# Will this change to a Trainium2 kernel pass its check?

The kernel runs 3 model parts in a row (switch, bloom560, glmedge) on the 8 cores of one Trainium2 chip. It is written with Tile and Bass and kept as a source tree under src/, which a build step joins into one file. The check builds it, runs it in the instruction-level simulator with the race detector on, and compares the outputs with a reference. The source before the change passes.

## The change

~~~diff
--- a/src/bloom560/outproj.py
+++ b/src/bloom560/outproj.py
@@ -3,6 +3,7 @@
 from src.common.kernel import ACTF, ALU
 from src.common.warm import warm
 HALVES = ((0, 512), (512, 1024))
+PARTS = ((0, 512), (512, 768), (768, 1024))
 def row_bias(k, i, lo, start=False):
     return k.nc.tensor.matmul(k.a.ps[:, lo : lo + 512], k.a.ones[0:1, :], k.a.brow2[0:1, i, lo : lo + 512], start=start, stop=False, skip_group_check=True)
 def begin(k):
@@ -14,19 +15,19 @@
 def project(k):
     nc, a = k.nc, k.a
     ticks = []
-    for lo, hi in HALVES:
+    for lo, hi in PARTS:
         for r in range(8):
             last = nc.tensor.matmul(a.ps[:, lo:hi], a.got2[:, r, :], a.wo2[:, r, lo:hi], start=False, stop=r == 7, skip_group_check=True)
         ticks.append(k.pe(last))
     return ticks
 def norm(k, ticks):
     nc, a, pe, v, s, dve, act = k.nc, k.a, k.pe, k.nc.vector, k.nc.scalar, k.dve, k.act
-    warm(k, 3, 12)
-    for i, (lo, hi) in enumerate(HALVES):
+    warm(k, 3, 8)
+    for i, (lo, hi) in enumerate(PARTS):
         pe.wait(v, ticks[i])
         last = v.bn_stats(out=a.st2[:, i, :], in_=a.ps[:, lo:hi])
     dve.wait(v, dve(last))
-    dve.wait(s, dve(v.bn_aggr(out=a.mv2[:], in_=a.st2[:, 0:2, :])))
+    dve.wait(s, dve(v.bn_aggr(out=a.mv2[:], in_=a.st2[:, 0:3, :])))
     act.wait(s, act(s.activation(a.mv2[:, 1:2], a.mv2[:, 1:2], ACTF.Ln, bias=EPS)))
     rstd = act(s.activation(a.mv2[:, 1:2], a.mv2[:, 1:2], ACTF.Exp, scale=-0.5))
     act.wait(v, rstd)
@@ -37,16 +38,16 @@
     dve.wait(nc.tensor, first)
     act.wait(nc.tensor, second)
     ready = {}
-    for odd, bank, eng in ((0, 2, v), (1, 7, s)):
-        zt = a.bank(bank, dtype=BF)
-        for t in range(odd, KT, 2):
-            last = nc.tensor.transpose(zt[:, 64 * (t - odd) : 64 * (t - odd) + 128], a.z3[:, t::KT], a.ident[:])
+    for tiles, bank, eng in (((1, 4, 7), 7, s), ((0, 2, 3, 5, 6), 2, v)):
+        zt = a.bank(bank, dtype=BF).rearrange("p (i t) -> p i t", t=128)
+        for i, t in enumerate(tiles):
+            last = nc.tensor.transpose(zt[:, i, :], a.z3[:, t::KT], a.ident[:])
         pe.wait(eng, pe(last))
-        for t in range(odd, KT, 2):
-            tile, out, g, b = zt[:, 64 * (t - odd) : 64 * (t - odd) + 128], a.h3t[:, t, :], a.gm2f[:, t : t + 1], a.bm2f[:, t : t + 1]
-            if odd:
-                ready[t] = act, act(s.activation(out, tile, ACTF.Identity, bias=b, scale=g))
+        for i, t in enumerate(tiles):
+            out, g, b = a.h3t[:, t, :], a.gm2f[:, t : t + 1], a.bm2f[:, t : t + 1]
+            if eng is s:
+                ready[t] = act, act(s.activation(out, zt[:, i, :], ACTF.Identity, bias=b, scale=g))
             else:
-                ready[t] = dve, dve(v.tensor_scalar(out, tile, g, b, op0=ALU.mult, op1=ALU.add))
+                ready[t] = dve, dve(v.tensor_scalar(out, zt[:, i, :], g, b, op0=ALU.mult, op1=ALU.add))
     return ready
 
--- a/src/bloom560/sections.py
+++ b/src/bloom560/sections.py
@@ -54,7 +54,7 @@
         outproj.begin(k)
         warm(k, 2, 7)
         ticks = outproj.project(k)
-        k.pe.wait(nc.sync, ticks[1])
+        k.pe.wait(nc.sync, ticks[-1])
         loaded = glm_load.load_gate_up(k) | {"g": gain}
         ready = outproj.norm(k, ticks)
         glm_front.own_rows(k)
--- a/src/common/kernel.py
+++ b/src/common/kernel.py
@@ -13,8 +13,9 @@
         self.act, self.dve = Counter(tc, "act", nc.scalar), Counter(tc, "dve", nc.vector)
         self.pid = nc.vector.partition_id()
         self.half = self.pid % 2
+        self.half_t = nc.tensor.partition_id() % 2
     def find_half(self):
-        self.half_t, self.half_s = self.nc.tensor.partition_id() % 2, self.nc.scalar.partition_id() % 2
+        self.half_s = self.nc.scalar.partition_id() % 2
     def find_index(self):
         self.pid_sp = self.nc.sync.partition_id()
         self.half_sp = self.pid_sp % 2
--- a/src/common/warm.py
+++ b/src/common/warm.py
@@ -3,13 +3,14 @@
     out = k.a.bank(bank) if isinstance(bank, int) else bank
     for _ in range(n):
         k.nc.tensor.matmul(out, k.a.zeros[:, 0:128], k.a.zeros[:], start=True, stop=True)
-def touch(k, pe="", act="", dve="", bank=7):
+def touch(k, pe="", act="", dve="", bank=7, spare=6):
     nc, column = k.nc, k.a.first_column
     for name in pe.split():
         nc.tensor.matmul(k.a.bank(bank)[0:1, 0:1], column(name), k.a.zeros[:, 0:1], start=True, stop=True)
-    for names, eng, c in ((act, nc.scalar, k.act), (dve, nc.vector, k.dve)):
-        for name in names.split():
-            last = eng.activation(column(name), k.a.zeros[:, 0:1], ACTF.Copy) if eng is nc.scalar else eng.memset(column(name), 0.0)
-        if names:
-            c.wait(eng, c(last))
+    for names, eng, c, row in ((act, nc.scalar, k.act, 0), (dve, nc.vector, k.dve, 32)):
+        cells = [column(name) for name in names.split()] + [k.a.bank(spare)[row : row + 1, 0:1]]
+        for cell in cells:
+            rows = slice(0, 128) if cell.shape[0] == 128 else slice(row, row + 1)
+            last = eng.activation(cell, k.a.zeros[rows, 0:1], ACTF.Copy) if eng is nc.scalar else eng.memset(cell, 0.0)
+        c.wait(eng, c(last))
 
--- a/src/glmedge/sections.py
+++ b/src/glmedge/sections.py
@@ -9,7 +9,7 @@
         dve="ps gate3 hid3 part3",
     ):
         k.nc.scalar.preload_act_table_set("silu_and_others")
-        touch(k, pe="w3g own3 y1b", act="x4 gate3 part3")
+        touch(k, pe="w3g own3 y1b", act="x4 gate3 part3", spare=4)
         mlp.residual(k)
         warm(k, 3, 11)
         turned = mlp.turn(k)
@@ -18,7 +18,7 @@
         mlp.down(k, mlp.gate_up(k, turned))
 def finish(k):
     with section(k, "glm_sum", pe="ps same16 parts3 zeros", act="ps zeros y2b", dve="ps y2b"):
-        touch(k, pe="same16", act="y2b")
+        touch(k, pe="same16", act="y2b", spare=4)
         warm(k, 3, 12)
         k.pe.wait(k.nc.sync, mlp.add_up(k))
 
--- a/src/switch/sections.py
+++ b/src/switch/sections.py
@@ -16,10 +16,10 @@
         pool=constants.ALL + " gx2 bx2 wext2 v1 mix1",
     ):
         nc.scalar.preload_act_table_set(LN_EXP)
+        k.find_half()
         first = constants.begin(k)
         k.pool.wait(nc.tensor, first)
-        warm(k, 3, 14)
-        k.find_half()
+        warm(k, 3, 10)
         got_x = front.load_x(k, 0)
         got_c = columns.direct(k, a.ga1, "switch_g_a", 6)
         got_w = qkv.load_w(k, (qkv.K,))
@@ -106,7 +106,7 @@
         outproj.begin(k)
         rest(k, "mix1")
         bloom_load.load_up(k, (0, 1))
-        touch(k, pe="wo1", act="sent", dve="h1", bank=6)
+        touch(k, pe="wo1", act="sent", dve="h1", bank=6, spare=5)
         ticks = outproj.project(k)
         outproj.select(k, ticks)
         finished(k, k.act, "sent")
~~~

## Review

Nothing has been printed yet beyond the change itself, which alters touch, the PSUM banks in outproj.norm, st2 and half_t. What do the lines in common show about bank, first_column and touch?

~~~text
$ grep -rnE 'touch\(|\.bank\(|def bank|first_column|find_half|half_t|half_s\b' src/common
src/common/warm.py:3:    out = k.a.bank(bank) if isinstance(bank, int) else bank
src/common/warm.py:6:def touch(k, pe="", act="", dve="", bank=7):
src/common/warm.py:7:    nc, column = k.nc, k.a.first_column
src/common/warm.py:9:        nc.tensor.matmul(k.a.bank(bank)[0:1, 0:1], column(name), k.a.zeros[:, 0:1], start=True, stop=True)
src/common/arena.py:26:    def first_column(self, name):
src/common/arena.py:31:    def bank(self, b, n=1, dtype=F32):
src/common/stream.py:23:    k.stream.load(getattr(k.a, name), k.a.first_column(name)[0:1, :], k.ins["bloom560_b_o"][0:1].unsqueeze(0))
src/common/softmax.py:31:        out = k.a.bank(2 * (u % 2), 2)
src/common/softmax.py:41:            out=self.s[:, u % 2, 0:n], in0=k.a.bank(2 * (u % 2), 2)[:, 0:n], in1=self.bias(head, tile, n), scale=-1.0, scalar=3.0e38,
src/common/softmax.py:59:                last = nc.tensor.transpose(k.a.bank(bank, dtype=BF)[:, 128 * (j - lo) : 128 * (j - lo) + 128], self.weights(self.p[:, u % 2, :], j), k.a.ident[:])
src/common/softmax.py:69:            self.t["copy", u, i] = c, c(copy(self.pt[:, u % 2, 128 * lo : 128 * hi], k.a.bank(bank, dtype=BF)[:, 0 : 128 * (hi - lo)]))
src/common/softmax.py:76:        out, v, n = k.a.bank(bank)[:, 128 * place : 128 * place + 65], self.v[:].rearrange("p j h e -> p j (h e)"), self.units[u][2] // 128
src/common/softmax.py:87:        out = k.a.bank(self.mixed(first)[0]).rearrange("p (u e) -> p u e", u=4)[:, at, :]
src/common/softmax.py:94:        turned = k.a.bank(self.mixed(first)[0], dtype=BF)[0:64, 0:512]
src/common/kernel.py:16:    def find_half(self):
src/common/kernel.py:17:        self.half_t, self.half_s = self.nc.tensor.partition_id() % 2, self.nc.scalar.partition_id() % 2
~~~

The common grep pointed to src/common/arena.py lines 26 and 31 for first_column and bank. How do those functions slice memory, and where is ps placed?

~~~text
$ cat -n src/common/arena.py | sed -n '1,80p'
1	from concourse import mybir
2	BF, F32, I32 = mybir.dt.bfloat16, mybir.dt.float32, mybir.dt.int32
3	SIZE = {BF: 2, F32: 4, I32: 4}
4	BYTES = 210_944
5	W0 = 0
6	WD2, WU2, WO2, WQ2 = 0, 65_536, 131_072, 147_456
7	A0 = 158_208
8	C0 = 206_848
9	def nbytes(free, dtype):
10	    n = SIZE[dtype]
11	    for x in free:
12	        n *= x
13	    return n
14	class Arena:
15	    def __init__(self, tc, *plans):
16	        nc = tc.nc
17	        nc.alloc_sbuf_tensor("arena", [128, BYTES], mybir.dt.uint8)
18	        base = nc.sbuf_base - BYTES
19	        self.plan = {}
20	        for plan in plans:
21	            for name, (offset, free, dtype) in plan.items():
22	                assert name not in self.plan and offset % 32 == 0 and offset + nbytes(free, dtype) <= BYTES, name
23	                self.plan[name] = (offset, free, dtype)
24	                setattr(self, name, nc.alloc_sbuf_tensor_at(name, [128, *free], dtype, offset=base + offset))
25	        self.ps = nc.alloc_psum_tensor("ps", [128, 4096], F32)
26	    def first_column(self, name):
27	        column = getattr(self, name)[:]
28	        while len(column.shape) > 2:
29	            column = column[:, 0]
30	        return column[:, 0:1]
31	    def bank(self, b, n=1, dtype=F32):
32	        view = self.ps[:, 512 * b : 512 * (b + n)]
33	        return view if dtype == F32 else view.bitcast(dtype)
34	def stack(base, *items, end=BYTES):
35	    plan, at = {}, base
36	    for name, free, dtype in items:
37	        plan[name] = (at, free, dtype)
38	        at += -(-nbytes(free, dtype) // 32) * 32
39	    assert at <= end, (items[-1][0], at, end)
40	    return plan
~~~

Where in src are st2, gm2f, bm2f, z3, h3t and mv2 named, so that their sizes and users can be seen?

~~~text
$ grep -rnE '\bst2\b|\bgm2f\b|\bbm2f\b|\bz3\b|\bh3t\b|\bmv2\b' src
src/bloom560/sections.py:15:        act="ps zeros y0b mv2 z2t",
src/bloom560/sections.py:16:        dve="y0b st2 mv2 z2 qa2 qb2 v2",
src/bloom560/sections.py:46:        pe="ps zeros ones brow2 ident y0b got2 wo2 z3 h3t hid2 y1b " + " ".join(f"wd2_{i}" for i in range(8)),
src/bloom560/sections.py:47:        act="ps zeros mv2 shift2 z3 h3t gm2f bm2f hid2 cols r3",
src/bloom560/sections.py:51:        touch(k, pe="wo2 wu2_0 wu2_3 wu2_6 wu2_2 wu2_7 wd2_0 wd2_1", act="hid2", dve="z3 h3t")
src/bloom560/sections.py:71:        finished(k, k.dve, *"ps st2 mv2 shift2 z3 h3t gm2f bm2f junk3 r3 strip3 w3g z4".split())
src/bloom560/mlp.py:17:                last = nc.tensor.matmul(bank[:, 128 * (m % 4) : 128 * (m % 4) + 128], w[:, 128 * m : 128 * m + 128], a.h3t[:, t, :], start=t == 0, stop=t == KT - 1)
src/bloom560/front.py:9:    one = dve(v.bn_stats(out=a.st2[:, 0, :], in_=a.y0b[:, 0:256]))
src/bloom560/front.py:11:    v.bn_stats(out=a.st2[:, 1, :], in_=a.y0b[:, 256:768])
src/bloom560/front.py:13:    dve.wait(v, dve(v.tensor_copy(a.st2[:, 2, :], a.st2[:, 0, :])))
src/bloom560/front.py:14:    dve.wait(s, dve(v.bn_aggr(out=a.mv2[:], in_=a.st2[:, 0:3, :])))
src/bloom560/front.py:15:    act.wait(s, act(s.activation(a.mv2[:, 1:2], a.mv2[:, 1:2], ACTF.Ln, bias=EPS)))
src/bloom560/front.py:16:    act.wait(v, act(s.activation(a.mv2[:, 1:2], a.mv2[:, 1:2], ACTF.Exp, scale=-0.5)))
src/bloom560/front.py:17:    dve.wait(nc.tensor, dve(v.tensor_scalar(a.z2[:], a.y0b[:], a.mv2[:, 0:1], a.mv2[:, 1:2], op0=ALU.subtract, op1=ALU.mult)))
src/bloom560/plan.py:16:    **stack(A0 + 22_016, ("hid2", [32, 128], BF), ("h3t", [8, 128], BF), ("z3", [1024], BF)),
src/bloom560/plan.py:21:        ("gm2", [8], BF), ("bm2", [8], BF), ("gm2f", [8], F32), ("bm2f", [8], F32), ("negm2", [16], F32), ("rec2", [8], F32), ("bias2", [4], F32), ("st2", [4, 6], F32), ("mv2", [2], F32), ("shift2", [1], F32), end=A0 + 48_160,
src/bloom560/outproj.py:27:        last = v.bn_stats(out=a.st2[:, i, :], in_=a.ps[:, lo:hi])
src/bloom560/outproj.py:29:    dve.wait(s, dve(v.bn_aggr(out=a.mv2[:], in_=a.st2[:, 0:2, :])))
src/bloom560/outproj.py:30:    act.wait(s, act(s.activation(a.mv2[:, 1:2], a.mv2[:, 1:2], ACTF.Ln, bias=EPS)))
src/bloom560/outproj.py:31:    rstd = act(s.activation(a.mv2[:, 1:2], a.mv2[:, 1:2], ACTF.Exp, scale=-0.5))
src/bloom560/outproj.py:33:    shift = dve(v.scalar_tensor_tensor(a.shift2[:], a.mv2[:, 0:1], -1.0, a.mv2[:, 1:2], op0=ALU.mult, op1=ALU.mult))
src/bloom560/outproj.py:34:    first = dve(v.tensor_scalar(a.z3[:, 0:512], a.ps[:, 0:512], a.mv2[:, 0:1], a.mv2[:, 1:2], op0=ALU.subtract, op1=ALU.mult))
src/bloom560/outproj.py:36:    second = act(s.activation(a.z3[:, 512:1024], a.ps[:, 512:1024], ACTF.Identity, bias=a.shift2[:], scale=a.mv2[:, 1:2]))
src/bloom560/outproj.py:43:            last = nc.tensor.transpose(zt[:, 64 * (t - odd) : 64 * (t - odd) + 128], a.z3[:, t::KT], a.ident[:])
src/bloom560/outproj.py:46:            tile, out, g, b = zt[:, 64 * (t - odd) : 64 * (t - odd) + 128], a.h3t[:, t, :], a.gm2f[:, t : t + 1], a.bm2f[:, t : t + 1]
src/bloom560/prepare.py:29:    for f, b in ((a.ga2f, a.ga2), (a.gx2f, a.gx2), (a.gm2f, a.gm2)):
src/bloom560/prepare.py:31:    cast = dve(v.tensor_copy(a.bm2f[:], a.bm2[:]))
src/switch/sections.py:121:        dve="ps gm1f hc relu1 hid1 eo back alibi2 slope2 ga2 gx2 gm2 bm2 ga2f gx2f gm2f bm2f wqkv2 wext2",
~~~

The changed outproj file is known only from the hunks. What do its begin function and the middle of norm read and wait for, in the version before the change?

~~~text
$ cat -n src/bloom560/outproj.py | sed -n '1,60p'
1	from src.bloom560.config import EPS, KT
2	from src.common.arena import BF
3	from src.common.kernel import ACTF, ALU
4	from src.common.warm import warm
5	HALVES = ((0, 512), (512, 1024))
6	def row_bias(k, i, lo, start=False):
7	    return k.nc.tensor.matmul(k.a.ps[:, lo : lo + 512], k.a.ones[0:1, :], k.a.brow2[0:1, i, lo : lo + 512], start=start, stop=False, skip_group_check=True)
8	def begin(k):
9	    nc, a = k.nc, k.a
10	    for lo, _ in HALVES:
11	        row_bias(k, 0, lo, start=True)
12	    for lo, hi, at in ((0, 512, 0), (512, 768, 512), (768, 1024, 0)):
13	        nc.tensor.matmul(a.ps[:, lo:hi], a.ident[:], a.y0b[:, at : at + hi - lo], start=False, stop=False, skip_group_check=True)
14	def project(k):
15	    nc, a = k.nc, k.a
16	    ticks = []
17	    for lo, hi in HALVES:
18	        for r in range(8):
19	            last = nc.tensor.matmul(a.ps[:, lo:hi], a.got2[:, r, :], a.wo2[:, r, lo:hi], start=False, stop=r == 7, skip_group_check=True)
20	        ticks.append(k.pe(last))
21	    return ticks
22	def norm(k, ticks):
23	    nc, a, pe, v, s, dve, act = k.nc, k.a, k.pe, k.nc.vector, k.nc.scalar, k.dve, k.act
24	    warm(k, 3, 12)
25	    for i, (lo, hi) in enumerate(HALVES):
26	        pe.wait(v, ticks[i])
27	        last = v.bn_stats(out=a.st2[:, i, :], in_=a.ps[:, lo:hi])
28	    dve.wait(v, dve(last))
29	    dve.wait(s, dve(v.bn_aggr(out=a.mv2[:], in_=a.st2[:, 0:2, :])))
30	    act.wait(s, act(s.activation(a.mv2[:, 1:2], a.mv2[:, 1:2], ACTF.Ln, bias=EPS)))
31	    rstd = act(s.activation(a.mv2[:, 1:2], a.mv2[:, 1:2], ACTF.Exp, scale=-0.5))
32	    act.wait(v, rstd)
33	    shift = dve(v.scalar_tensor_tensor(a.shift2[:], a.mv2[:, 0:1], -1.0, a.mv2[:, 1:2], op0=ALU.mult, op1=ALU.mult))
34	    first = dve(v.tensor_scalar(a.z3[:, 0:512], a.ps[:, 0:512], a.mv2[:, 0:1], a.mv2[:, 1:2], op0=ALU.subtract, op1=ALU.mult))
35	    dve.wait(s, shift)
36	    second = act(s.activation(a.z3[:, 512:1024], a.ps[:, 512:1024], ACTF.Identity, bias=a.shift2[:], scale=a.mv2[:, 1:2]))
37	    dve.wait(nc.tensor, first)
38	    act.wait(nc.tensor, second)
39	    ready = {}
40	    for odd, bank, eng in ((0, 2, v), (1, 7, s)):
41	        zt = a.bank(bank, dtype=BF)
42	        for t in range(odd, KT, 2):
43	            last = nc.tensor.transpose(zt[:, 64 * (t - odd) : 64 * (t - odd) + 128], a.z3[:, t::KT], a.ident[:])
44	        pe.wait(eng, pe(last))
45	        for t in range(odd, KT, 2):
46	            tile, out, g, b = zt[:, 64 * (t - odd) : 64 * (t - odd) + 128], a.h3t[:, t, :], a.gm2f[:, t : t + 1], a.bm2f[:, t : t + 1]
47	            if odd:
48	                ready[t] = act, act(s.activation(out, tile, ACTF.Identity, bias=b, scale=g))
49	            else:
50	                ready[t] = dve, dve(v.tensor_scalar(out, tile, g, b, op0=ALU.mult, op1=ALU.add))
51	    return ready
~~~

The changed touch in switch_dispatch follows outproj.begin and writes bank 5 rows 0 and 32, column 0, from ScalarE and VectorE. Which banks do begin, project and select of src/switch/outproj.py hold, and who waits?

~~~text
$ cat -n src/switch/outproj.py | sed -n '1,60p'
1	from src.common.arena import BF
2	from src.common.kernel import ACTF, ALU
3	from src.common.norm import mean_square
4	from src.common.warm import warm
5	from src.switch.config import D, EPS
6	WIDE = ((0, 512), (512, 768))
7	def begin(k):
8	    for lo, hi in WIDE:
9	        k.nc.tensor.matmul(k.a.ps[:, lo:hi], k.a.ident[:], k.a.xo[:, lo:hi], start=True, stop=False)
10	def project(k):
11	    nc, a = k.nc, k.a
12	    ticks = []
13	    for lo, hi in WIDE:
14	        for r in range(8):
15	            last = nc.tensor.matmul(a.ps[:, lo:hi], a.got1[:, r, :], a.wo1[:, r, lo:hi], start=False, stop=r == 7)
16	        ticks.append(k.pe(last))
17	    return ticks
18	def select(k, ticks):
19	    nc, a, pe, act, dve = k.nc, k.a, k.pe, k.act, k.dve
20	    v, s = nc.vector, nc.scalar
21	    pe.wait(s, ticks[0])
22	    squared = act(mean_square(nc, s, a.junk_s[:, 0:512], a.ps[:, 0:512], D, a.rr[:, 0:1]))
23	    act.wait(v, squared)
24	    cast = [dve(v.tensor_copy(a.h1[:, 0:512], a.ps[:, 0:512]))]
25	    pe.wait(v, ticks[1])
26	    cast.append(dve(v.tensor_copy(a.h1[:, 512:D], a.ps[:, 512:D])))
27	    dve.wait(s, cast[1])
28	    act.wait(v, act(mean_square(nc, s, a.junk_s[:, 512:D], a.ps[:, 512:D], D, a.rr[:, 1:2])))
29	    dve.wait(s, dve(v.tensor_scalar(a.rr[:, 0:1], a.rr[:, 0:1], a.rr[:, 1:2], EPS, op0=ALU.add, op1=ALU.add)))
30	    act.wait(s, act(s.activation(a.rr[:, 0:1], a.rr[:, 0:1], ACTF.Ln)))
31	    rstd = act(s.activation(a.rr[:, 0:1], a.rr[:, 0:1], ACTF.Exp, scale=-0.5))
32	    for (lo, hi), tick in zip(WIDE, cast):
33	        dve.wait(nc.tensor, tick)
34	        for h in range(2):
35	            last = nc.tensor.matmul(a.ps[:, 1024 * (h + 1) + lo : 1024 * (h + 1) + hi], a.sel[:, h, :], a.h1[:, lo:hi], start=True, stop=True)
36	    pe(last)
37	    act.wait(v, rstd)
38	    dve.wait(v, dve(v.tensor_copy(a.rhl[:, 0:1], a.rr[:, 0:1])))
39	    dve.wait(nc.tensor, dve(v.tensor_tensor(a.rhl[:, 1:2], a.rr[:, 0:1], a.rhl[:, 0:1], op=ALU.subtract)))
40	    for h in range(2):
41	        last = nc.tensor.matmul(a.bank(6)[:, 2 * h : 2 * h + 2], a.sel[:, h, :], a.rhl[:], start=True, stop=True)
42	    pe.wait(v, pe(last))
43	    copied = dve(v.tensor_copy(a.rr[:, 2:6], a.bank(6)[:, 0:4]))
44	    dve.wait(v, copied)
45	    dve.wait(nc.tensor, copied)
46	    warm(k, 6, 9)
47	    terms = a.rr[:, 2:6].rearrange("p (h t) -> p h t", t=2)
48	    scaled = dve(v.tensor_tensor(a.rr[:, 6:8], terms[:, :, 0], terms[:, :, 1], op=ALU.add))
49	    for eng, c, h in ((s, act, 0), (v, dve, 1)):
50	        dve.wait(eng, scaled)
51	        rows, scale = a.ps[:, 1024 * (h + 1) : 1024 * (h + 1) + D], a.rr[:, 6 + h : 7 + h]
52	        c(s.activation(a.sent[:, h, :], rows, ACTF.Copy, scale=scale) if eng is s else v.tensor_scalar_mul(a.sent[:, h, :], rows, scale))
~~~

The glmedge sections take spare bank 4 in the changed touch. What do its sections declare, and what stands around both touch calls?

~~~text
$ cat -n src/glmedge/sections.py | sed -n '1,40p'
1	from src.common.order import section
2	from src.common.warm import touch, warm
3	from src.glmedge import mlp
4	def feed(k):
5	    with section(
6	        k, "glm_mlp",
7	        pe="ps w3g w3u x4n x4 own3 y1b hid3 wd3 zeros ident",
8	        act="ps zeros gate3 part3 x4",
9	        dve="ps gate3 hid3 part3",
10	    ):
11	        k.nc.scalar.preload_act_table_set("silu_and_others")
12	        touch(k, pe="w3g own3 y1b", act="x4 gate3 part3")
13	        mlp.residual(k)
14	        warm(k, 3, 11)
15	        turned = mlp.turn(k)
16	        k.pe.wait(k.nc.sync, k.pe.n)
17	        warm(k, 3, 3)
18	        mlp.down(k, mlp.gate_up(k, turned))
19	def finish(k):
20	    with section(k, "glm_sum", pe="ps same16 parts3 zeros", act="ps zeros y2b", dve="ps y2b"):
21	        touch(k, pe="same16", act="y2b")
22	        warm(k, 3, 12)
23	        k.pe.wait(k.nc.sync, mlp.add_up(k))
~~~

The glmedge sections call mlp.residual, turn, gate_up, down and add_up after the touches. Which PSUM columns do these functions write and read, and which waits stand before each?

~~~text
$ cat -n src/glmedge/mlp.py | sed -n '1,80p'
1	from src.common.arena import BF
2	from src.common.kernel import ACTF, ALU
3	from src.glmedge.config import FT, KT
4	BANKS = (0, 1, 2, 7)
5	def fold(k, loaded, name, tiles):
6	    a, v, dve = k.a, k.nc.vector, k.dve
7	    if "g" in loaded:
8	        for ticket in loaded.pop("g"):
9	            v.wait_ge(*ticket)
10	        dve.wait(v, dve(v.tensor_copy(a.g3f[:], a.g3[:])))
11	    for ticket in loaded.pop(name, ()):
12	        v.wait_ge(*ticket)
13	    w = a.w3g if name == "gate" else a.w3u
14	    for t in tiles:
15	        last = v.tensor_scalar_mul(w[:, 0, t, :], w[:, 0, t, :], a.g3f[:, 0, t : t + 1])
16	    dve.wait(v, dve(last))
17	    for t in tiles:
18	        last = v.scalar_tensor_tensor(w[:, 0, t, :], w[:, 1, t, :], a.g3f[:, 1, t : t + 1], w[:, 0, t, :], op0=ALU.mult, op1=ALU.add)
19	    dve(last)
20	def turn(k):
21	    nc, a, act = k.nc, k.a, k.act
22	    ticks = []
23	    for half, bank in enumerate((5, 6)):
24	        out = a.bank(bank, dtype=BF)[:, 0:512]
25	        for t in range(4):
26	            last = nc.tensor.transpose(out[:, 128 * t : 128 * t + 128], a.x4n[:, 4 * half + t :: KT], a.ident[:])
27	        k.pe.wait(nc.scalar, k.pe(last))
28	        ticks.append(act(nc.scalar.copy(a.x4[:, 4 * half : 4 * half + 4, :], out.rearrange("p (k r) -> p k r", k=4))))
29	    return ticks
30	def gate_up(k, turned):
31	    nc, a, pe, v, s, dve, act = k.nc, k.a, k.pe, k.nc.vector, k.nc.scalar, k.dve, k.act
32	    hid = a.hid3[:].rearrange("p m t -> p (m t)")
33	    ticks = []
34	    for i, w in enumerate((a.w3g, a.w3u)):
35	        for first, n in ((0, 4), (4, 2)):
36	            for m in range(first, first + n):
37	                out = a.bank(3 + 2 * i + first // 4)[:, 128 * (m % 4) : 128 * (m % 4) + 128]
38	                for t in range(KT):
39	                    act.wait(nc.tensor, turned[i or t // 4])
40	                    last = nc.tensor.matmul(out, w[:, 0, t, 128 * m : 128 * m + 128], a.x4[:, t, :], start=t == 0, stop=t == KT - 1)
41	            tick = pe(last)
42	            pe.wait(v if i else s, tick)
43	            lo, hi = 128 * first, 128 * (first + n)
44	            if i == 0:
45	                gate = act(s.activation(a.gate3[:, lo:hi], a.bank(3 + first // 4)[:, 0 : hi - lo], ACTF.Silu))
46	            else:
47	                act.wait(v, gate)
48	                ticks.append(dve(v.tensor_tensor(hid[:, lo:hi], a.gate3[:, lo:hi], a.bank(5 + first // 4)[:, 0 : hi - lo], op=ALU.mult)))
49	    return ticks
50	def residual(k):
51	    a = k.a
52	    for n in range(4):
53	        k.nc.tensor.matmul(a.bank(BANKS[n]), a.own3[0:32, :], a.y1b[0:32, 512 * (n % 2) : 512 * (n % 2) + 512], start=True, stop=False)
54	def down(k, hid):
55	    nc, a, pe = k.nc, k.a, k.pe
56	    for n in range(4):
57	        for m in range(FT):
58	            k.dve.wait(nc.tensor, hid[m // 4])
59	            last = nc.tensor.matmul(a.bank(BANKS[n]), a.hid3[:, m, :], a.wd3[:, m, 512 * n : 512 * n + 512], start=False, stop=m == FT - 1)
60	        eng, c, copy = (nc.vector, k.dve, nc.vector.tensor_copy) if n % 2 else (nc.scalar, k.act, nc.scalar.copy)
61	        pe.wait(eng, pe(last))
62	        c(copy(a.part3[:, 512 * n : 512 * n + 512], a.bank(BANKS[n])))
63	def add_up(k):
64	    nc, a, pe = k.nc, k.a, k.pe
65	    for n in range(4):
66	        cols, out = slice(512 * n, 512 * n + 512), a.bank(BANKS[n])[0:16, :]
67	        tick = pe(nc.tensor.matmul(out, a.same16[:], a.parts3[:, cols], start=True, stop=True))
68	        eng, c, copy = (nc.vector, k.dve, nc.vector.tensor_copy) if n % 2 else (nc.scalar, k.act, nc.scalar.copy)
69	        pe.wait(eng, tick)
70	        c(copy(a.y2b[0:16, cols], out))
71	    return tick
~~~

In src/glmedge/mlp.py gate_up writes bank 4 after waits on act ticks at line 39, and those lines showed no DVE wait before it. Which pages of docs speak of the race detector and of accesses to the same bank?

~~~text
$ grep -rnE 'tile_critical|critical bod|race detector|same bank|vector clock|happens.before' docs
(library or docs, not printed)
~~~

The docs grep pointed to docs/trainium-docs/memories/02-psum.md lines 187 to 206, saying that unordered accesses by two engines to one bank and quadrant are reported whatever their bytes. Which accesses and exceptions does that page state, and does it bear on columns 512 to 1024?

~~~text
$ cat -n docs/trainium-docs/memories/02-psum.md | sed -n '183,212p'
(library or docs, not printed)
~~~

The docs grep named PsumBankConflict as the report for unordered accesses of one bank and quadrant. Where in the library is it raised or described?

~~~text
$ grep -rnE 'PsumBankConflict|psum_bank_conflict|BankConflict' lib/concourse
(library or docs, not printed)
~~~

The psum page says disjoint columns in one bank still count. The library grep pointed to lib/concourse/race_detector.pyi line 44. Does its description carve out any exception?

~~~text
$ cat -n lib/concourse/race_detector.pyi | sed -n '1,80p'
(library or docs, not printed)
~~~

The changed ready comes from ScalarE for tiles 1, 4, 7 and VectorE for 0, 2, 3, 5, 6, and mlp.up consumes it. In which order does src/bloom560/mlp.py wait and write banks 3 to 6?

~~~text
$ cat -n src/bloom560/mlp.py | sed -n '1,50p'
1	from src.bloom560.config import FT, KT
2	from src.bloom560.outproj import HALVES, row_bias
3	from src.common.columns import turned
4	from src.common.kernel import ACTF
5	def up(k, ready):
6	    nc, a, pe, act, s = k.nc, k.a, k.pe, k.act, k.nc.scalar
7	    ticks = []
8	    for g in range(FT // 4):
9	        bank = a.bank(3 + g % 4)
10	        if g >= 4:
11	            act.wait(nc.tensor, ticks[g - 4])
12	        for m in range(4 * g, 4 * g + 4):
13	            for t in range(KT):
14	                if g == 0:
15	                    ready[t][0].wait(nc.tensor, ready[t][1])
16	                w = getattr(a, f"wu2_{t}")
17	                last = nc.tensor.matmul(bank[:, 128 * (m % 4) : 128 * (m % 4) + 128], w[:, 128 * m : 128 * m + 128], a.h3t[:, t, :], start=t == 0, stop=t == KT - 1)
18	        pe.wait(s, pe(last))
19	        for m in range(4 * g, 4 * g + 4):
20	            last = s.activation(a.hid2[:, m, :], bank[:, 128 * (m % 4) : 128 * (m % 4) + 128], ACTF.Gelu_apprx_tanh, bias=turned(a, "bloom560_b_up", m))
21	        ticks.append(act(last))
22	    return ticks
23	def down(k, ticks, late):
24	    nc, a = k.nc, k.a
25	    done = []
26	    for lo, hi in HALVES:
27	        row_bias(k, 1, lo)
28	        for m in range(FT):
29	            k.act.wait(nc.tensor, ticks[m // 4])
30	            if lo == 0 and m % 4 == 0 and m // 4 in late:
31	                nc.tensor.wait_ge(*late[m // 4])
32	            w = getattr(a, f"wd2_{m // 4}")
33	            last = nc.tensor.matmul(a.ps[:, lo:hi], a.hid2[:, m, :], w[:, m % 4, lo:hi], start=False, stop=m == FT - 1, skip_group_check=True)
34	        done.append(k.pe(last))
35	    return done
~~~

Two unordered PSUM pairs remain: bank 1 in outproj and bank 4 in glm_mlp. Does the check report a race?

## Verdict

1. PARTS splits bank 1 (columns 512 to 1023) into columns 512-767 and 768-1023. In the old norm, VectorE read bank 1 only after ticks[1], which followed the last matmul into it.
2. Now VectorE's second bn_stats waits for ticks[1] alone, while TensorE goes on with the eight matmuls of the third part in the same bank, with no wait on VectorE. 02-psum.md line 206 and race_detector.pyi lines 44-49 say that byte overlap is irrelevant: unordered access by two engines to one bank and quadrant is a PsumBankConflict. This risk weighs most and likely fires.
3. In glm_mlp touch now makes VectorE write bank 4, row 32. gate_up writes bank 4 after act ticks (glmedge/mlp.py line 39). ScalarE's touch is ordered by those ticks, VectorE's is not: likely a second race.
4. Closed: switch_dispatch bank 5 (select waits for cast, which follows squared); bloom_mlp bank 6 (all of ready); glm_sum (banks 0, 1, 2, 7, 3). Rows 0 and 32 lie in different quadrants.
5. Closed: st2 has four rows; five transposes take 1280 bytes of bank 2; mlp.up waits for each ready tile; ticks[-1] guards the load as before.
6. Open, weighed low: half_t read in the constructor, likely harmless.
7. The outcome is an unordered pair in PSUM.

Forecast: data race.

## The check

~~~text
tile_stack_switch_bloom560_glmedge.py: 40 modules, 1700 lines
E   concourse.bass_interp.WorkerRaceCondition: Worker process crashed during simulation: 1 (exit code 1), 2 (exit code 1), 3 (exit code 1), 4 (exit code 1), 5 (exit code 1), 6 (exit code 1), 7 (exit code 1), 8 (exit code 1)
E   Worker 1 raised bass_rust.PsumBankConflict: PSUM bank conflict (core 0): DVE READ(ps) and the earlier PE WRITE(ps) both use PSUM bank 1, partitions 0-31, and nothing orders them: the earlier instruction is PE instruction #972 and engine DVE is only synchronized with PE instructions through #968. Two engines may not access one 2048-byte PSUM bank within the same 32-partition quadrant at the same time, reads included and whether or not their bytes overlap (here partitions 0-127 on PE and 0-127 on DVE): the bank is one single-ported RAM per partition and the hardware does not arbitrate. On trn2 the NEFF runs to completion and NRT reports TRAINIUM_NC_ERROR_TYPE_PSUM_COLLISION (NRT_EXEC_COMPLETED_WITH_ERR, code 1004), a colliding read can return corrupted data and a colliding Activation or DVE write is mostly dropped; measured for every pairing of a PE write, an Activation read or write and a DVE read or write in one block, clean across quadrants and across banks. Order the two with a semaphore wait, or put them on different banks. (neuron-cc's scheduler fences such pairs, in a pass c
E   Prior Instruction I-2751 :  PE Matmult out=[dt.float32@ps_set+768:[[4096, 128], [1, 256]]] in=[dt.bfloat16@timed_kernel/wo2_194_set+3840:[[8192, 128], [1, 256]], dt.bfloat16@timed_kernel/got2_214_set+384:[[1024, 128], [1, 128]]] start_tensor_calc=False stop_tensor_calc=False tile_size=(128, 128) tile_position=(0, 0)  layer=timed_kernel
E   Current Instruction I-2772 : DVE BNStats wait:S[pe]>=156 out=[dt.float32@timed_kernel/st2_234_set+6:[[24, 128], [1, 6]]] in=[dt.float32@ps_set+512:[[4096, 128], [1, 256]]]  layer=timed_kernel
E   Prior WRITE AP: PhysicalAccessPattern(ap=[[4096, 128], [1, 256]], offset=768, dtype=dt.float32, dynamic_ap_info=None, memref='ps', memsetref='ps_set', shape_register=None, bass_ap=None)
E   Current READ AP: PhysicalAccessPattern(ap=[[4096, 128], [1, 256]], offset=512, dtype=dt.float32, dynamic_ap_info=None, memref='ps', memsetref='ps_set', shape_register=None, bass_ap=None)
E   Prior Instruction Traceback:
E     File "test_sim_stack_switch_bloom560_glmedge.py", line 1161, in test_tile_stack_switch_bloom560_glmedge
E       _rtest()
E     File "test_sim_stack_switch_bloom560_glmedge.py", line 867, in test_tile_stack_switch_bloom560_glmedge
E       _ret = tile_stack_switch_bloom560_glmedge_kernel(tc, ins, outs)
E     File "src/main.py:29, in tile_stack_switch_bloom560_glmedge_kernel
E       schedule__run(k)
E     File "src/schedule.py:26, in schedule__run
E       bloom560_sections__feed(k)
E     File "src/bloom560/sections.py:56, in bloom560_sections__feed
E       ticks = bloom560_outproj__project(k)
E     File "src/bloom560/outproj.py:20, in bloom560_outproj__project
E       last = nc.tensor.matmul(a.ps[:, lo:hi], a.got2[:, r, :], a.wo2[:, r, lo:hi], start=False, stop=r == 7, skip_group_check=True)
E   Current Instruction Traceback:
E     File "test_sim_stack_switch_bloom560_glmedge.py", line 1161, in test_tile_stack_switch_bloom560_glmedge
E       _rtest()
E     File "test_sim_stack_switch_bloom560_glmedge.py", line 867, in test_tile_stack_switch_bloom560_glmedge
E       _ret = tile_stack_switch_bloom560_glmedge_kernel(tc, ins, outs)
E     File "src/main.py:29, in tile_stack_switch_bloom560_glmedge_kernel
E       schedule__run(k)
E     File "src/schedule.py:26, in schedule__run
E       bloom560_sections__feed(k)
E     File "src/bloom560/sections.py:59, in bloom560_sections__feed
E       ready = bloom560_outproj__norm(k, ticks)
E     File "src/bloom560/outproj.py:28, in bloom560_outproj__norm
E       last = v.bn_stats(out=a.st2[:, i, :], in_=a.ps[:, lo:hi])
E   (The other workers' errors are in this exception's `raised`, and on stderr.)
1 failed
~~~

## Finding the cause

The run reported DVE reading columns 512 to 767 of bank 1 with I-2772 while PE wrote columns 768 to 1023 with I-2751, as step 2 held. Do the other workers report the same bank, and does any message name bank 4?

~~~text
$ grep -rnE 'PSUM bank [0-9]|raised bass_rust' check.log
446:E   Worker 1 raised bass_rust.PsumBankConflict: PSUM bank conflict (core 0): DVE READ(ps) and the earlier PE WRITE(ps) both use PSUM bank 1, partitions 0-31, and nothing orders them: the earlier instruction is PE instruction #972 and engine DVE is only synchronized with PE instructions through #968. Two engines may
~~~

Besides bank 1, the glm_mlp touch of bank 4 by VectorE was left unproved, with an exchange standing before the section. What do the functions in src/common/exchange.py make VectorE and TensorE wait for?

~~~text
$ cat -n src/common/exchange.py | sed -n '1,80p'
1	from concourse import mybir
2	from concourse.replica_groups import get_cc_xor_peer_info
3	from src.common.arena import BF
4	from src.common.kernel import CORES
5	def exchange(k, parts, **pattern):
6	    sent = k.nc.gpsimd.remote_dma_broadcast_local_sem_inc * len(parts)
7	    with k.tc.collective(replica_groups=CORES, shared_outs=[out for out, _ in parts], sems=len(parts) + 1) as cc:
8	        for (out, in_), sem in zip(parts, cc.sems):
9	            inc = cc.remote_dma_broadcast_einops(out, in_, remote_sem=sem, local_sem=cc.sems[-1], **pattern)
10	            cc.wait_inc(sem, inc, acquire=[out])
11	        cc.wait_inc(cc.sems[-1], sent, acquire_for_writing=[in_ for _, in_ in parts], block_collective=True)
12	def on_rank0(k, work):
13	    for arm in k.tc.SwitchCoreId([mybir.EngineType.SP], n=128):
14	        if arm.logical % 8 == 0:
15	            work()
16	def to_rank0(k, part, every, place):
17	    tc = k.tc
18	    with tc.collective(replica_groups=CORES, shared_outs=[every], sems=1, stream=part.tensor.name) as cc:
19	        for arm in tc.SwitchCoreId([mybir.EngineType.Pool], n=128):
20	            rank = arm.logical % 8
21	            if rank:
22	                peer = get_cc_xor_peer_info(arm.logical, rank, node_id_4=arm.node_id_4)
23	                route = dict(pid=peer.peer_pid, routing_id=peer.peer_routing_id, dma_engine_mask=peer.peer_dma_mask)
24	                cc.remote_dma(place(rank), part, remote_sem=cc.sems[0], **route)
25	                continue
26	            cc.wait_entry_barrier(synchronizes=[])
27	            masks = [get_cc_xor_peer_info(arm.logical ^ r, r, node_id_4=arm.node_id_4).peer_dma_mask for r in range(1, 8)]
28	            cc.wait_inc(cc.sems[0], sum(mask.bit_count() for mask in masks), acquire=[every])
29	class Rows:
30	    def __init__(self, k, tile, every, out):
31	        self.k, self.tile, self.through_hbm = k, tile, every is None
32	        self.every = k.nc.dram_tensor(f"{tile.name}_all", [8, 128, tile.shape[1]], BF) if self.through_hbm else every
33	        self.rows = out[:, :].rearrange("(b r j) f -> b j r f", b=4, r=8)
34	    def own(self):
35	        self.k.nc.sync.dma_start(out=self.rows[:, :, 0, :], in_=self.tile[:])
36	    def send(self):
37	        every, hbm = self.every, self.through_hbm
38	        to_rank0(self.k, self.tile[:], every[:, :, :], (lambda rank: every[rank, :, :]) if hbm else (lambda rank: every[:, rank, :]))
39	    def store(self, blocks):
40	        for b in blocks:
41	            rows = slice(32 * b, 32 * b + 32)
42	            part = self.every[1:, rows, :].rearrange("r j f -> j r f") if self.through_hbm else self.every[rows, 1:, :]
43	            self.k.nc.sync.dma_start(out=self.rows[b, :, 1:, :], in_=part)
44	def blocks_to_rank0(k, tile, every, out):
45	    k.nc.sync.dma_start(out=out[0:16, :], in_=tile[0:16, :])
46	    to_rank0(k, tile[0:16, :], every[:, :], lambda rank: every[16 * rank : 16 * rank + 16, :])
47	    on_rank0(k, lambda: k.nc.sync.dma_start(out=out[16:, :], in_=every[16:, :]))
~~~

The front of glmedge reads columns of ps in round_rows, which the later half of bloom_mlp calls. Does src/glmedge/front.py split a bank between a writer and a reader, and which tick does it wait for?

~~~text
$ cat -n src/glmedge/front.py | sed -n '1,40p'
1	import concourse.bass as bass
2	from src.common.kernel import ACTF, ALU
3	from src.common.order import finished
4	from src.common.norm import mean_square
5	from src.bloom560.outproj import HALVES
6	from src.glmedge.config import EPS, R
7	def constants(k):
8	    a, g, pool = k.a, k.nc.gpsimd, k.pool
9	    pool.wait(g, pool(g.memset(a.strip3[:], 0.0)))
10	    pool(g.affine_select(out=a.strip3[:], in_=a.strip3[:], pattern=[[-2, 240]], compare_op=ALU.not_equal, fill=1.0, base=223, channel_multiplier=1))
11	def own_rows(k):
12	    return k.dve(k.nc.vector.tensor_copy(k.a.own3[:], k.a.strip3[:, bass.ds(112 - k.pid * 16, 128)]))
13	def round_rows(k, done):
14	    nc, a, pe, v, s, dve, act = k.nc, k.a, k.pe, k.nc.vector, k.nc.scalar, k.dve, k.act
15	    (lo, mid), (_, hi) = HALVES
16	    pe.wait(v, done[0])
17	    one = dve(v.tensor_copy(a.y1b[:, lo:mid], a.ps[:, lo:mid]))
18	    finished(k, dve, "y1b")
19	    dve.wait(v, one)
20	    dve(mean_square(nc, v, a.junk3[:], a.y1b[:, lo:mid], R, a.r3[:, 0:1]))
21	    pe.wait(s, done[1])
22	    two = act(s.copy(a.y1b[:, mid:hi], a.ps[:, mid:hi]))
23	    finished(k, act, "y1b")
24	    act.wait(v, two)
25	    dve.wait(v, dve.n)
26	    dve.wait(v, dve(mean_square(nc, v, a.junk3[:], a.y1b[:, mid:hi], R, a.r3[:, 1:2])))
27	    dve.wait(s, dve(v.tensor_scalar(a.r3[:, 0:1], a.r3[:, 0:1], a.r3[:, 1:2], EPS, op0=ALU.add, op1=ALU.add)))
28	    act.wait(s, act(s.activation(a.r3[:, 0:1], a.r3[:, 0:1], ACTF.Ln)))
29	    return two, act(s.activation(a.r3[:, 0:1], a.r3[:, 0:1], ACTF.Exp, scale=-0.5))
30	def scale(k, two, rstd):
31	    k.act.wait(k.nc.vector, rstd)
32	    k.dve(k.nc.vector.tensor_scalar_mul(k.a.z4[0:32, :], k.a.y1b[0:32, :], k.a.r3[0:32, 0:1]))
~~~

The verdict names neither bloom_attention nor the banks of mixed. Which banks does src/common/softmax.py use for scores, turned weights and mixed rows, and which waits of TensorE stand before each?

~~~text
$ cat -n src/common/softmax.py | sed -n '1,80p'
1	from src.common.arena import BF
2	from src.common.kernel import ACTF, ALU
3	COLUMNS = (slice(0, 65), slice(65, 130))
4	def spread(half, i, n, turned):
5	    if n == 4:
6	        return [(half.rearrange("p s (b j) -> p b s j", b=2), turned.rearrange("p (b s j) -> p b s j", b=2, s=8))]
7	    pairs, at = [], 0
8	    while n:
9	        m, b, s = 2 - i % 2 if n > 1 else 1, i // 2, 4 * (i % 2)
10	        pairs.append((half[:, s : s + 4 * m, 32 * b : 32 * b + 32], turned[:, at : at + 128 * m].rearrange("p (s j) -> p s j", j=32)))
11	        i, n, at = i + m, n - m, at + 128 * m
12	    return pairs
13	class Units:
14	    key = v = s = p = pt = nat = negm = rec = back = None
15	    units = on_dve = ()
16	    def __init__(self, k):
17	        self.k, self.t, self.last = k, {}, len(self.units) - 1
18	    def wait(self, engine, *key):
19	        counter, tick = self.t[key]
20	        counter.wait(engine, tick)
21	    def mixed(self, u):
22	        return (6 + u // 4 % 2 if u < self.last else 7 - u // 4 % 2), self.units[u][1] % 4
23	    def halves(self, u):
24	        n = self.units[u][2] // 128
25	        mid = (n + 1) // 2 if u == self.last else n
26	        return [(i, lo, hi, bank) for i, lo, hi, bank in ((0, 0, mid, 4 + u % 2), (1, mid, n, 0)) if lo < hi]
27	    def score(self, u):
28	        k, nc, (head, tile, n) = self.k, self.k.nc, self.units[u]
29	        if u >= 2:
30	            self.wait(nc.tensor, "max", u - 2)
31	        out = k.a.bank(2 * (u % 2), 2)
32	        for x in range(0, n, 512):
33	            last = nc.tensor.matmul(out[:, x : min(n, x + 512)], self.q(head, tile), self.key[:, x : min(n, x + 512)], start=True, stop=True)
34	        self.t["score", u] = k.pe, k.pe(last)
35	    def maximum(self, u):
36	        k, v, (head, tile, n) = self.k, self.k.nc.vector, self.units[u]
37	        self.wait(v, "score", u)
38	        if u >= 2:
39	            self.wait(v, "exp", u - 2, 0)
40	        self.t["max", u] = k.dve, k.dve(v.tensor_tensor_reduce(
41	            out=self.s[:, u % 2, 0:n], in0=k.a.bank(2 * (u % 2), 2)[:, 0:n], in1=self.bias(head, tile, n), scale=-1.0, scalar=3.0e38,
42	            op0=ALU.add, op1=ALU.min, accum_out=self.negm[:, u : u + 1],
43	        ))
44	    def exp(self, u):
45	        k, s = self.k, self.k.nc.scalar
46	        self.wait(s, "max", u)
47	        if u >= 2:
48	            self.wait(s, "turn", u - 2, 0)
49	        for i, lo, hi, _ in self.halves(u):
50	            x = slice(128 * lo, 128 * hi)
51	            self.t["exp", u, i] = k.act, k.act(s.activation(self.p[:, u % 2, x], self.s[:, u % 2, x], ACTF.Exp, bias=self.negm[:, u : u + 1], scale=-1.0))
52	    def turn(self, u, only=slice(None)):
53	        k, nc = self.k, self.k.nc
54	        for i, lo, hi, bank in self.halves(u)[only]:
55	            self.wait(nc.tensor, "exp", u, i)
56	            if u >= 2:
57	                self.wait(nc.tensor, *(("max", u - 1) if i else ("copy", u - 2, 0)))
58	            for j in range(lo, hi):
59	                last = nc.tensor.transpose(k.a.bank(bank, dtype=BF)[:, 128 * (j - lo) : 128 * (j - lo) + 128], self.weights(self.p[:, u % 2, :], j), k.a.ident[:])
60	            self.t["turn", u, i] = k.pe, k.pe(last)
61	    def copy(self, u):
62	        k, nc = self.k, self.k.nc
63	        on_dve = u in self.on_dve or u == self.last
64	        eng, c, copy = (nc.vector, k.dve, nc.vector.tensor_copy) if on_dve else (nc.scalar, k.act, nc.scalar.copy)
65	        for i, lo, hi, bank in self.halves(u):
66	            self.wait(eng, "turn", u, i)
67	            if u >= 2 and not i:
68	                self.wait(eng, "mix", u - 2)
69	            self.t["copy", u, i] = c, c(copy(self.pt[:, u % 2, 128 * lo : 128 * hi], k.a.bank(bank, dtype=BF)[:, 0 : 128 * (hi - lo)]))
70	    def mix(self, u):
71	        k, nc, (bank, place), taken = self.k, self.k.nc, self.mixed(u), COLUMNS[self.units[u][0]]
72	        if u % 4 == 0 and u >= 8:
73	            self.wait(nc.tensor, "sent", u - 8)
74	        if u == self.last:
75	            self.wait(nc.tensor, "sent", u - 7)
76	        out, v, n = k.a.bank(bank)[:, 128 * place : 128 * place + 65], self.v[:].rearrange("p j h e -> p j (h e)"), self.units[u][2] // 128
77	        for i, lo, hi, _ in self.halves(u):
78	            self.wait(nc.tensor, "copy", u, i)
79	            for j in range(lo, hi):
80	                last = nc.tensor.matmul(out, self.pt[:, u % 2, 128 * j : 128 * j + 128], v[:, j, taken], start=j == 0, stop=j == n - 1)
~~~

All eight workers crashed, but only worker 1's message is printed; it names bank 1 and not bank 4, so bank 4 is still open. exchange.py showed no VectorE instruction that would order glm_mlp; front.py reads ps in whole banks; softmax.py puts mixed in banks 6 and 7 behind copy waits. Does one wait on the last tick clear bank 1?

The message names bank 1: VectorE's bn_stats I-2772 reads columns 512 to 767 after a wait for pe 156, while TensorE's matmul I-2751 (PE #972) writes columns 768 to 1023. VectorE is ordered with TensorE only through #968. PARTS in src/bloom560/outproj.py cuts the old half (512, 1024) in two, and both pieces lie in one bank of 512 columns. project issues the eight matmuls of the third part right after it ticks the second, and norm lets bn_stats of the second part start at ticks[1]. Reader and writer share the bank in each quadrant with nothing between them. The line of the change that set it off is PARTS with the wait on ticks[i]; before, ticks[1] followed the last matmul into bank 1.

~~~diff
--- a/src/bloom560/outproj.py
+++ b/src/bloom560/outproj.py
@@ -24,7 +24,7 @@
     nc, a, pe, v, s, dve, act = k.nc, k.a, k.pe, k.nc.vector, k.nc.scalar, k.dve, k.act
     warm(k, 3, 8)
     for i, (lo, hi) in enumerate(PARTS):
-        pe.wait(v, ticks[i])
+        pe.wait(v, ticks[-1] if i else ticks[0])
         last = v.bn_stats(out=a.st2[:, i, :], in_=a.ps[:, lo:hi])
     dve.wait(v, dve(last))
     dve.wait(s, dve(v.bn_aggr(out=a.mv2[:], in_=a.st2[:, 0:3, :])))
~~~

The bank 1 conflict will go, because VectorE reads bank 1 only after the last matmul of project. The run will then likely stop in glm_mlp with a PsumBankConflict on bank 4, between VectorE's memset of row 32 in touch and the matmuls of gate_up, since no wait of TensorE on VectorE was found there.

~~~text
tile_stack_switch_bloom560_glmedge.py: 40 modules, 1700 lines
E   concourse.bass_interp.WorkerRaceCondition: Worker process crashed during simulation: 2 (exit code 1), 3 (exit code 1), 4 (exit code 1), 5 (exit code 1), 6 (exit code 1), 7 (exit code 1), 8 (exit code 1)
E   Worker 2 raised bass_rust.PsumBankConflict: PSUM bank conflict (core 1): PE WRITE(ps) and the earlier DVE WRITE(ps) both use PSUM bank 4, partitions 32-63, and nothing orders them: the earlier instruction is DVE instruction #286 and engine PE is only synchronized with DVE instructions through #269. Two engines may not access one 2048-byte PSUM bank within the same 32-partition quadrant at the same time, reads included and whether or not their bytes overlap (here partitions 32-32 on DVE and 0-127 on PE): the bank is one single-ported RAM per partition and the hardware does not arbitrate. On trn2 the NEFF runs to completion and NRT reports TRAINIUM_NC_ERROR_TYPE_PSUM_COLLISION (NRT_EXEC_COMPLETED_WITH_ERR, code 1004), a colliding read can return corrupted data and a colliding Activation or DVE write is mostly dropped; measured for every pairing of a PE write, an Activation read or write and a DVE read or write in one block, clean across quadrants and across banks. Order the two with a semaphore wait, or put them on different banks. (neuron-cc's scheduler fences such pairs, in a pas
E   Prior Instruction I-3448 : DVE Memset wait:S[load1]>=80 out=[dt.float32@ps_set+133120:[[4096, 1], [1, 1]]] mode=Const constant=0  update:S[dve]++1 layer=timed_kernel
E   Current Instruction I-3517 :  PE Matmult out=[dt.float32@ps_set+2048:[[4096, 128], [1, 128]]] in=[dt.bfloat16@timed_kernel/x4_248_set:[[1024, 128], [1, 128]], dt.bfloat16@timed_kernel/w3g_237_set+512:[[12288, 128], [1, 128]]] start_tensor_calc=True stop_tensor_calc=False tile_size=(128, 128) tile_position=(0, 0)  layer=timed_kernel
E   Prior WRITE AP: PhysicalAccessPattern(ap=[[4096, 1], [1, 1]], offset=133120, dtype=dt.float32, dynamic_ap_info=None, memref='ps', memsetref='ps_set', shape_register=None, bass_ap=None)
E   Current WRITE AP: PhysicalAccessPattern(ap=[[4096, 128], [1, 128]], offset=2048, dtype=dt.float32, dynamic_ap_info=None, memref='ps', memsetref='ps_set', shape_register=None, bass_ap=None)
E   Prior Instruction Traceback:
E     File "test_sim_stack_switch_bloom560_glmedge.py", line 1161, in test_tile_stack_switch_bloom560_glmedge
E       _rtest()
E     File "test_sim_stack_switch_bloom560_glmedge.py", line 867, in test_tile_stack_switch_bloom560_glmedge
E       _ret = tile_stack_switch_bloom560_glmedge_kernel(tc, ins, outs)
E     File "src/main.py:29, in tile_stack_switch_bloom560_glmedge_kernel
E       schedule__run(k)
E     File "src/schedule.py:29, in schedule__run
E       glmedge_sections__feed(k)
E     File "src/glmedge/sections.py:12, in glmedge_sections__feed
E       common_warm__touch(k, pe="w3g own3 y1b", act="x4 gate3 part3", spare=4)
E     File "src/common/warm.py:14, in common_warm__touch
E       last = eng.activation(cell, k.a.zeros[rows, 0:1], common_kernel__ACTF.Copy) if eng is nc.scalar else eng.memset(cell, 0.0)
E   Current Instruction Traceback:
E     File "test_sim_stack_switch_bloom560_glmedge.py", line 1161, in test_tile_stack_switch_bloom560_glmedge
E       _rtest()
E     File "test_sim_stack_switch_bloom560_glmedge.py", line 867, in test_tile_stack_switch_bloom560_glmedge
E       _ret = tile_stack_switch_bloom560_glmedge_kernel(tc, ins, outs)
E     File "src/main.py:29, in tile_stack_switch_bloom560_glmedge_kernel
E       schedule__run(k)
E     File "src/schedule.py:29, in schedule__run
E       glmedge_sections__feed(k)
E     File "src/glmedge/sections.py:18, in glmedge_sections__feed
E       glmedge_mlp__down(k, glmedge_mlp__gate_up(k, turned))
E     File "src/glmedge/mlp.py:40, in glmedge_mlp__gate_up
E       last = nc.tensor.matmul(out, w[:, 0, t, 128 * m : 128 * m + 128], a.x4[:, t, :], start=t == 0, stop=t == glmedge_config__KT - 1)
E   (The other workers' errors are in this exception's `raised`, and on stderr.)
1 failed
~~~

Yes for bank 1, as no bank 1 conflict is printed any more; core 1 now reports bank 4, partitions 32 to 63, for DVE Memset I-3448 and PE matmul I-3517. Does a TensorE wait on VectorE's tick, placed before gate_up in glm_mlp, let the check pass?

The message names bank 4, partitions 32 to 63: VectorE's memset I-3448 (DVE #286) from touch at src/common/warm.py line 14 and TensorE's matmul I-3517 from gate_up at src/glmedge/mlp.py line 40. TensorE is synchronized with VectorE through #269. The change makes touch give VectorE a cell of the spare bank even with an empty dve list, and src/glmedge/sections.py sets spare=4. gate_up writes bank 4 for m = 4 and 5 after waits on turned, which are act ticks; the matmuls that wait on dve ticks stand in down, later. ScalarE's row 0 is ordered by turned, VectorE's row 32 by nothing. Another spare gives no free bank, since residual, warm, gate_up and turn write banks 0 to 7 in this section.

~~~diff
--- a/src/glmedge/sections.py
+++ b/src/glmedge/sections.py
@@ -13,6 +13,7 @@
         mlp.residual(k)
         warm(k, 3, 11)
         turned = mlp.turn(k)
+        k.dve.wait(k.nc.tensor, k.dve.n)
         k.pe.wait(k.nc.sync, k.pe.n)
         warm(k, 3, 3)
         mlp.down(k, mlp.gate_up(k, turned))
~~~

TensorE will wait for dve 1, the tick of touch's memset, before gate_up writes bank 4, so this conflict will go. The memset does not depend on later TensorE work of the section, so no deadlock is expected. The check will likely pass with outputs equal to the reference within its tolerance.

~~~text
tile_stack_switch_bloom560_glmedge.py: 40 modules, 1701 lines
Relative error of output 0 in the simulator: 4.361e-03
Relative error of output 1 in the simulator: 7.084e-03
Relative error of output 2 in the simulator: 8.276e-03
1 passed
~~~

The fix was run again with one part left out at a time (lines of the changed kernel):
- src/bloom560/outproj.py:27: needed; without it: E   concourse.bass_interp.WorkerRaceCondition: Worker process crashed during simulation: 1 (exit code 1), 2 (exit code 1), 3 (exit code 1), 4 (exit code 1), 5 (exit code 1), 6 (exit code 1), 7 (exit c
- src/glmedge/sections.py:16: needed; without it: E   concourse.bass_interp.WorkerRaceCondition: Worker process crashed during simulation: 1 (exit code 1), 2 (exit code 1), 3 (exit code 1), 4 (exit code 1), 5 (exit code 1), 6 (exit code 1), 8 (exit c

## Why

PARTS in src/bloom560/outproj.py put columns 512 to 767 and 768 to 1023 of ps, both in bank 1, behind separate ticks. VectorE's second bn_stats waited for ticks[1], and nothing ordered it with TensorE's matmuls of the third part; the first run reported PsumBankConflict on bank 1. With that wait moved to ticks[-1], the message printed next named bank 4 instead: touch in glm_mlp, with spare=4, made VectorE write row 32 (DVE #286), while TensorE was synchronized with VectorE only through #269 at gate_up's matmul. With a TensorE wait on the dve count before gate_up the check passed, and leaving out either edit brought WorkerRaceCondition back. In these runs bank 1 failed where bn_stats waited on a tick ahead of TensorE's last project matmul into that bank, and held where the tick followed it.

Read before the verdict: src/common/arena.py:1-80, src/bloom560/outproj.py:1-60, src/switch/outproj.py:1-60, src/glmedge/sections.py:1-40, src/glmedge/mlp.py:1-80, docs/trainium-docs/memories/02-psum.md:183-212, lib/concourse/race_detector.pyi:1-80, src/bloom560/mlp.py:1-50.
